# Will this change to a Trainium2 kernel pass its check?

The kernel runs 3 model parts in a row (lintf, moonenc, read2) on the 8 cores of one Trainium2 chip. It is written with Tile and Bass and kept as a source tree under src/, which a build step joins into one file. The check builds it, runs it in the instruction-level simulator with the race detector on, and compares the outputs with a reference. The source before the change passes.

## The change

~~~diff
--- a/src/common/arena.py
+++ b/src/common/arena.py
@@ -18,11 +18,11 @@
     ("hT", [128, 8, 768], BF),
     ("wq", [128, 8, 128], BF), ("wk", [128, 8, 128], BF), ("wv", [128, 8, 128], BF),
     ("qz", [128, 2, 768], BF), ("kT", [128, 768], BF), ("vaug", [128, 6, 2, 65], BF),
-    ("sT0", [128, 1408], BF), ("sT1", [128, 1408], BF),
-    ("elu", [128, 2, 256], F32),
+    ("elu0", [128, 2, 256], F32), ("elu1", [128, 2, 256], F32),
     ("mixn", [128, 6, 128], BF), ("mixT", [128, 768], BF),
     ("in_st", [128, 6, 2, 6], F32), ("in_mv", [128, 6, 2], F32), ("den", [128, 4], F32),
 )
+LINTF_SCORES = rows(LINTF_FRONT["hn0"][0], *((f"sT{g}{h}", [128, 1408], BF) for g in range(2) for h in range(2)))
 LINTF_MID = rows(
     116736,
     ("w_o", [128, 8, 1024], BF),
@@ -36,9 +36,9 @@
 )
 LINTF_OUT = rows(LINTF_MID["h2n"][0], ("y0", [96, 1024], BF))
 MOON_W = {
-    **rows(116736, ("mw_up", [128, 4, 1664], BF), ("m_bdown", [96, 2, 416], BF)),
+    **rows(116736, ("mw_up", [128, 4, 1664], BF), ("m_bdown", [96, 2, 416], BF), ("mw_qkv", [104, 4, 3, 52], BF)),
     **rows(133120, ("mw_o", [52, 8, 416], BF)),
-    **rows(149504, ("mw_down", [128, 13, 416], BF), ("mw_qkv", [104, 4, 3, 52], BF)),
+    **rows(149504, ("mw_down", [128, 13, 416], BF)),
 }
 MOON = rows(
     161792,
@@ -94,9 +94,9 @@
     ("power", [128, 1], F32), ("spare", [128, 1], F32), ("o_st", [96, 2, 6], F32), ("o_mv", [96, 2], F32),
 )
 PLAN = {}
-for part in (LINTF_FRONT, LINTF_MID, LINTF_OUT, CONST, MOON_W, MOON, MOON_LATE, MOON_X, MOON_OUT, TABLE, READ_W, READ):
+for part in (LINTF_FRONT, LINTF_SCORES, LINTF_MID, LINTF_OUT, CONST, MOON_W, MOON, MOON_LATE, MOON_X, MOON_OUT, TABLE, READ_W, READ):
     PLAN.update({k: v for k, v in part.items() if k != "end"})
-assert MOON["end"][0] <= 180224 and MOON_LATE["end"][0] <= 192512 and LINTF_FRONT["end"][0] <= 116736 and CONST["end"][0] <= SIZE, (LINTF_FRONT["end"], CONST["end"])
+assert MOON_W["end"][0] <= 160320 and MOON["end"][0] <= 180224 and MOON_LATE["end"][0] <= 192512 and LINTF_FRONT["end"][0] <= 116736 and CONST["end"][0] <= SIZE, (LINTF_FRONT["end"], CONST["end"])
 def psum(nc):
     return [nc.alloc_psum_tensor(f"pair{k}", [128, 2, 512], F32) for k in range(4)]
 
--- a/src/common/sems.py
+++ b/src/common/sems.py
@@ -5,11 +5,12 @@
     "pe3": "in_s_ps a_sT",
     "pe4": "in_mix a_mix",
     "pe5": "in_mix_tp a_mix_tp",
+    "pe6": "in_warm a_warm s_warm g_warm",
     "dve0": "in_ln o_hn f_y a_rot b_y d_y s_m e_dg",
     "dve1": "in_hT_v o_hT0 m_y0 a_qkT1 s_acc e_out1",
     "dve2": "in_qk a_max",
     "dve3": "in_mixn a_mixn",
-    "dve4": "in_hn",
+    "dve4": "in_hn s_sum",
     "act0": "in_hT_a o_hT1 m_gelu a_qkT0 b_hid s_p e_out0",
     "act1": "in_elu m_y1 a_p s_al",
     "act2": "in_mixT a_mixT s_pT",
--- a/src/lintf/attend.py
+++ b/src/lintf/attend.py
@@ -6,11 +6,13 @@
 def scores(e, g):
     pe, qz, kT = e.pe, e.sb("qz"), e.sb("kT")
     pe.wait_ge(e.sem("in_qk"), g + 1)
+    if g == 0:
+        pe.wait_ge(e.sem("in_v"), 1)
     for h in (0, 1):
-        sT = e.sb(f"sT{h}")
+        sT = e.sb(f"sT{g % 2}{h}")
         for p in range(g + 1):
             u = g * (g + 1) + h * (g + 1) + p
-            ps, left = e.bank(6 + u % 2, [128, 512], F32), e.sem(f"in_s{u % 2}")
+            ps, left = e.bank(4 + u % 2, [128, 512], F32), e.sem(f"in_s{u % 2}")
             if u > 1:
                 pe.wait_ge(left, u // 2)
             for r in (0, 1):
@@ -35,7 +37,7 @@
         pe.wait_ge(e.sem("in_hT_v"), 1)
         pe.wait_ge(e.sem("in_hT_a"), 2)
     for h in (0, 1):
-        sT, units = e.sb(f"sT{h}"), (g + 1) * (g + h + 1)
+        sT, units = e.sb(f"sT{g % 2}{h}"), (g + 1) * (g + h + 1)
         for b in (0, 1):
             pe.wait_ge(e.sem(f"in_s{b}"), (units + 1 - b) // 2)
         for t in (0, 1):
@@ -50,9 +52,11 @@
     v.reciprocal(den[:], den[:]).then_inc(e.sem("in_mixn"), 1)
     v.wait_ge(e.sem("in_mixn"), 3 * g + 2)
     v.tensor_tensor(mixn.rearrange("p t (h d) -> p (t h) d", h=2), ps[:, :, 0:64], den[:].unsqueeze(2).to_broadcast([128, 4, 64]), ALU.mult).then_inc(e.sem("in_mixn"), 1)
-    flat = e.bank(3, [128, 2, 128], BF)
+def turn(e, g):
+    pe, flat, mixn = e.pe, e.bank(3, [128, 2, 128], BF), e.sb("mixn")[:, 2 * g : 2 * g + 2, :]
     pe.wait_ge(e.sem("in_mixn"), 3 * g + 3)
-    pe.wait_ge(e.sem("in_mixT"), g)
+    if g:
+        pe.wait_ge(e.sem("in_mixT"), g)
     pipe.transposes(pe, [(flat[:, t, :], mixn[:, t, :]) for t in (0, 1)], e.sb("ident")[:]).then_inc(e.sem("in_mix_tp"), 1)
     e.act.wait_ge(e.sem("in_mix_tp"), g + 1)
     e.act.copy(e.sb("mixT")[:, 256 * g : 256 * g + 256], flat.rearrange("p t f -> p (t f)")).then_inc(e.sem("in_mixT"), 1)
--- a/src/lintf/front.py
+++ b/src/lintf/front.py
@@ -1,4 +1,4 @@
-from src.common import exchange
+from src.common import exchange, pipe
 from src.lintf import attend, norm_in, project, qkv
 def section(e):
     s, sb = e.sem, e.sb
@@ -13,14 +13,15 @@
         (s("in_v_ps"), 3): [sb("hT")[:], sb("wv")[:]],
         (s("in_xb"), 1): [sb("x_own")[:], sb("row")[:], sb("xb")[:]],
         (s("in_elu"), 6): [sb("vec")[:]],
-        (s("in_qk"), 3): [sb("elu")[:], sb("vec")[:], e.pairs[2][:]],
-        (s("in_v"), 3): [sb("bv")[:], e.pairs[2][:]],
+        (s("in_qk"), 3): [sb("elu0")[:], sb("elu1")[:], sb("vec")[:], e.pairs[0][:], e.pairs[3][:]],
+        (s("in_v"), 3): [sb("bv")[:], e.pairs[0][:], e.pairs[3][:]],
         (s("in_s_ps"), 12): [sb("qz")[:], sb("kT")[:]],
-        (s("in_s0"), 6): [e.pairs[3][:], sb("mask3")[:]], (s("in_s1"), 6): [e.pairs[3][:], sb("mask3")[:]],
-        (s("in_mix"), 3): [sb("sT0")[:], sb("sT1")[:], sb("vaug")[:]],
+        (s("in_s0"), 6): [e.pairs[2][:], sb("mask3")[:]], (s("in_s1"), 6): [e.pairs[2][:], sb("mask3")[:]],
+        (s("in_mix"), 3): [*(sb(f"sT{g}{h}")[:] for g in (0, 1) for h in (0, 1)), sb("vaug")[:]],
         (s("in_mixn"), 9): [sb("den")[:]],
-        (s("in_mix_tp"), 3): [sb("mixn")[:], sb("ident")[:]],
+        (s("in_mix_tp"), 3): [sb("mixn")[:]],
         (s("in_mixT"), 3): [sb("mixT")[:], e.pairs[1][:]],
+        (s("in_warm"), 1): [sb("ident")[:], sb("mask3")[:], e.pairs[3][:]],
     }
     with e.tc.tile_critical(name="lintf_front", done=done):
         e.pool.memset(sb("vaug")[:, :, :, 64:65], 1.0).then_inc(s("in_one"), 1)
@@ -49,16 +50,20 @@
         norm_in.evacuate(e, 2)
         qkv.project(e, 1)
         qkv.soften(e, 1)
-        attend.scores(e, 0)
         qkv.activate(e, 1)
         qkv.project(e, 2)
         qkv.soften(e, 2)
+        attend.scores(e, 0)
+        qkv.activate(e, 2)
+        attend.scores(e, 1)
         attend.mix(e, 0)
-        attend.scores(e, 1)
-        qkv.activate(e, 2)
+        attend.scores(e, 2)
+        attend.turn(e, 0)
         attend.mix(e, 1)
-        attend.scores(e, 2)
+        attend.turn(e, 1)
         attend.mix(e, 2)
+        attend.turn(e, 2)
+        pipe.keep_warm(e.pe, e.bank(7, [128, 384]), sb("ident")[:], sb("mask3")[:].rearrange("p b t -> p (b t)"), 8).then_inc(s("in_warm"), 1)
 def run(e):
     with exchange.meet(e, [e.sb("mix_r")]) as cc:
         section(e)
--- a/src/lintf/mlp.py
+++ b/src/lintf/mlp.py
@@ -28,7 +28,7 @@
         eng = e.act if n else e.dve
         eng.wait_ge(e.sem("m_dn"), d + 1)
         (eng.copy(out, src) if n else eng.tensor_copy(out, src)).then_inc(e.sem(f"m_y{n}"), 1)
-def run(e, early, late, n, units):
+def run(e, loads, n, units):
     s, sb = e.sem, e.sb
     done = {
         (s("m_up"), 8): [sb("h2T_all")[:], sb("w_mup")[:]],
@@ -40,9 +40,7 @@
     with exchange.meet(e, [sb("yr0"), sb("yr1")], sems=2) as cc:
         with e.tc.tile_critical(name="lintf_mlp", done=done):
             e.sp.wait_ge(s("m_up"), 1)
-            n = stream.feed(e, done, early, n)
-            e.sp.wait_ge(s("m_up"), 8)
-            n = stream.feed(e, done, late, n)
+            n = stream.feed(e, done, loads, n)
             up(e)
             down(e)
             table.flips(e, done, *units, banks=[4, 5, 6, 7])
--- a/src/lintf/plan.py
+++ b/src/lintf/plan.py
@@ -13,10 +13,11 @@
 def first(ins):
     x = ins["lintf_x"][:, :].rearrange("(g p k) f -> g p k f", p=128, k=2)
     x = [(f"x{g}", x[g]) for g in range(3)]
-    return [x[0], x[1], *((f"w{n}", _rows(ins[f"lintf_w_{n}"])) for n in "qkv"), x[2]]
+    wq, wk, wv = ((f"w{n}", _rows(ins[f"lintf_w_{n}"])) for n in "qkv")
+    bias = [(f"b{n}", _vec(ins[f"lintf_b_{n}"])) for n in "qk"]
+    return [x[0], x[1], wq, x[2], wk, wv, *bias, ("bv", _bcast(ins["lintf_b_v"], 128))]
 def vectors(ins):
-    i = {k[6:]: v for k, v in ins.items() if k.startswith("lintf_")}
-    return [("ga", _vec(i["g_a"])), ("ba", _vec(i["b_a"])), ("bq", _vec(i["b_q"])), ("bk", _vec(i["b_k"])), ("bv", _bcast(i["b_v"], 128))]
+    return [("ga", _vec(ins["lintf_g_a"])), ("ba", _vec(ins["lintf_b_a"]))]
 def middle(ins):
     i = {k[6:]: v for k, v in ins.items() if k.startswith("lintf_")}
     return [
--- a/src/lintf/qkv.py
+++ b/src/lintf/qkv.py
@@ -3,29 +3,27 @@
 from src.common.arena import F32
 from src.lintf import config as C
 ALU, ACTF = mybir.AluOpType, mybir.ActivationFunctionType
+BANKS = (4, 6, 0)
 def project(e, g):
     pe, hT = e.pe, e.sb("hT")
     tok = slice(256 * g, 256 * g + 256)
-    qk, v = e.bank(4, [128, 2, 256], F32), e.bank(5, [128, 2, 128], F32)
+    qk, v = e.bank(BANKS[g], [128, 2, 256], F32), e.bank(BANKS[g] + 1, [128, 2, 128], F32)
     if g:
         pe.wait_ge(e.sem("in_hT_v"), g)
-        pe.wait_ge(e.sem("in_qk"), g)
     pe.wait_ge(e.sem("in_hT_a"), g + 1)
     for n, w in enumerate(("wq", "wk")):
         last = pipe.accumulate(pe, qk[:, n, :], [(e.sb(w)[:, c, :], hT[:, c, tok]) for c in range(C.KC)])
     last.then_inc(e.sem("in_qk_ps"), 1)
-    if g:
-        pe.wait_ge(e.sem("in_v"), g)
     for t in (0, 1):
         rows = slice(256 * g + 128 * t, 256 * g + 128 * t + 128)
         last = pipe.accumulate(pe, v[:, t, :], [(hT[:, c, rows], e.sb("wv")[:, c, :]) for c in range(C.KC)])
     last.then_inc(e.sem("in_v_ps"), 1)
 def soften(e, g):
-    a, vec, elu, qk = e.act, e.sb("vec"), e.sb("elu"), e.bank(4, [128, 2, 256], F32)
+    a, vec, elu, qk = e.act, e.sb("vec"), e.sb(f"elu{g % 2}"), e.bank(BANKS[g], [128, 2, 256], F32)
     a.wait_ge(e.sem("in_qk_ps"), g + 1)
-    if g:
-        a.wait_ge(e.sem("in_qk"), g)
-    else:
+    if g == 2:
+        a.wait_ge(e.sem("in_qk"), 1)
+    elif g == 0:
         a.wait_ge(e.sem("in_vec"), 2)
     for n in (0, 1):
         last = a.activation(elu[:, n, :], qk[:, n, :], ACTF.Relu, bias=vec[:, C.NBQ + n : C.NBQ + n + 1], scale=-1.0)
@@ -33,8 +31,8 @@
     a.wait_ge(e.sem("in_elu"), 2 * g + 1)
     a.activation(elu[:], elu[:], ACTF.Exp, scale=-1.0).then_inc(e.sem("in_elu"), 1)
 def activate(e, g):
-    v, vec, elu, tok = e.dve, e.sb("vec"), e.sb("elu"), slice(256 * g, 256 * g + 256)
-    qk, ps_v = e.bank(4, [128, 2, 256], F32), e.bank(5, [128, 2, 2, 64], F32)
+    v, vec, elu, tok = e.dve, e.sb("vec"), e.sb(f"elu{g % 2}"), slice(256 * g, 256 * g + 256)
+    qk, ps_v = e.bank(BANKS[g], [128, 2, 256], F32), e.bank(BANKS[g] + 1, [128, 2, 2, 64], F32)
     v.wait_ge(e.sem("in_v_ps"), g + 1)
     if g == 0:
         v.wait_ge(e.sem("in_vec"), 2)
--- a/src/moonenc/layer.py
+++ b/src/moonenc/layer.py
@@ -1,5 +1,5 @@
 from concourse import mybir
-from src.common import evac, exchange, stream
+from src.common import evac, exchange, pipe, stream
 from src.moonenc import attend, config as C, mlp, norm, qkv
 from src.read2 import table
 ACTF = mybir.ActivationFunctionType
@@ -15,8 +15,9 @@
         (s("a_p"), tiles): [e.pairs[1][:], e.pairs[2][:]],
         (s("a_mix"), tiles): [sb("m_vaug")[:], *(sb(f"m_pT{k}")[:] for k in range(3))],
         (s("a_mixn"), 4): [sb("m_inv")[:]],
-        (s("a_mix_tp"), 2): [sb("m_mixn")[:], sb("ident")[:]],
+        (s("a_mix_tp"), 2): [sb("m_mixn")[:]],
         (s("a_mixT"), 2): [sb("m_mixT")[:], e.pairs[3][:]],
+        (s("a_warm"), 1): [sb("ident")[:], sb("mask3")[:], e.pairs[1][:]],
         (s("a_spare"), 1): [sb("spare")[:], sb("power")[:]],
     }
     with exchange.meet(e, [sb("m_mix_r")]) as cc:
@@ -39,12 +40,13 @@
                     attend.finish(e, 0)
             attend.mix(e, tiles - 1)
             attend.finish(e, 1)
+            pipe.keep_warm(e.pe, e.bank(2, [128, 384]), sb("ident")[:], sb("mask3")[:].rearrange("p b t -> p (b t)"), 6).then_inc(s("a_warm"), 1)
             evac.table(e, ACTF.Gelu_apprx_tanh).then_inc(s("a_spare"), 1)
             if units[1]:
                 table.flips(e, done, *units, banks=[0, 1])
         exchange.scatter(cc, sb("m_mix_r")[:], sb("m_mixT")[:], "R p (S t) -> S p R t", block=True)
     return n
-def block(e, layer, x, loads, n, units):
+def block(e, layer, x, loads, n, units, y0_all=None):
     s, sb, last = e.sem, e.sb, layer == C.LAYERS - 1
     out = sb("m_y") if last else sb("m_x")
     got = sb("y1_all") if last else sb("m_hT_all")
@@ -61,7 +63,9 @@
     done[(s("b_spare"), 1)] = [sb("spare")[:], sb("power")[:]]
     if not last:
         done[(s("b_ln"), chain)] += [sb("m_x")[:], sb("m_ga")[:], sb("m_hT")[:]]
-    with exchange.meet(e, [got]) as cc:
+    with exchange.meet(e, [got] if y0_all is None else [got, y0_all], sems=2) as cc:
+        if y0_all is not None:
+            exchange.gather(cc, y0_all[:, :], sb("y0")[:], "R p c -> S (R p) c", slot=1)
         with e.tc.tile_critical(name="moon_block", done=done):
             e.sp.wait_ge(s("b_o"), 1)
             n = stream.feed(e, done, loads, n)
--- a/src/moonenc/plan.py
+++ b/src/moonenc/plan.py
@@ -6,9 +6,10 @@
         *((f"m_{n}", i[n][:, :].rearrange("(n p) d -> p n d", p=128)) for n in ("cos", "sin")),
         *((f"m_{n.replace('_', '')}", i[n][:, :].rearrange("l (p c) -> p l c", c=4)) for n in ("g_a", "g_m")),
     ]
-def attention(ins, layer):
-    out = [("mw_qkv", ins[f"moonenc_w_{n}"][layer].rearrange("(p c) e -> p c e", c=4), lambda t, k=k: t[:, :, k, :]) for k, n in enumerate("qkv")]
-    return [*out, ("mw_o", ins["moonenc_w_o"][layer].rearrange("(r p) n -> p r n", p=52))]
+def qkv(ins, layer):
+    return [("mw_qkv", ins[f"moonenc_w_{n}"][layer].rearrange("(p c) e -> p c e", c=4), lambda t, k=k: t[:, :, k, :]) for k, n in enumerate("qkv")]
+def out(ins, layer):
+    return [("mw_o", ins["moonenc_w_o"][layer].rearrange("(r p) n -> p r n", p=52))]
 def up(ins, layer):
     return [
         ("mw_up", ins["moonenc_w_up"][layer].rearrange("(p c) n -> p c n", c=4), lambda t: t[:104]),
--- a/src/read2/gate.py
+++ b/src/read2/gate.py
@@ -39,7 +39,8 @@
         (s("g_in"), 2): [sb("y1_all")[:]],
         (s("g_n"), 4): [sb("r_x")[:], sb("r_sq")[:], sb("r_ss")[:], sb("r_gm")[:], sb("power")[:]],
         (s("g_t"), 2): [sb("r_h")[:], e.pairs[0][:]],
-        (s("g_h"), 6): [sb("r_hT6")[:], sb("r_gu")[:], sb("r_a")[:], sb("r_hid")[:], sb("r_hidT")[:], sb("ident")[:], e.pairs[0][:], e.pairs[1][:]],
+        (s("g_h"), 6): [sb("r_hT6")[:], sb("r_gu")[:], sb("r_a")[:], sb("r_hid")[:], sb("r_hidT")[:], e.pairs[0][:], e.pairs[1][:]],
+        (s("g_warm"), 1): [sb("ident")[:], sb("mask3")[:], e.pairs[2][:]],
     }
     with e.tc.tile_critical(name="read_gate", done=done):
         intake(e)
@@ -48,4 +49,5 @@
         norm.rms(e, sb("r_x")[:], sb("r_h")[:], sb("r_gm")[:], 0, s("g_n"))
         flip(e)
         hidden(e)
+        pipe.keep_warm(e.pe, e.bank(4, [128, 384]), sb("ident")[:], sb("mask3")[:].rearrange("p b t -> p (b t)"), 10).then_inc(s("g_warm"), 1)
 
--- a/src/read2/readout.py
+++ b/src/read2/readout.py
@@ -32,6 +32,16 @@
     a.activation(e.sb(f"r_p{g % 2}")[:], ps, ACTF.Exp, bias=nm, accum_out=e.sb("r_s")[:, g : g + 1]).then_inc(e.sem("s_p"), 1)
     if g:
         a.activation(e.sb("r_al")[:, g : g + 1], _max(e, g - 1), ACTF.Exp, bias=nm).then_inc(e.sem("s_al"), 1)
+def total(e, g):
+    v, l, s = e.dve, e.sb("r_l"), e.sem("s_sum")
+    out, own = e.sb("r_ml")[:, 1:2] if g == LAST else l[:, g : g + 1], e.sb("r_s")[:, g : g + 1]
+    v.wait_ge(e.sem("s_p"), g + 1)
+    if g:
+        v.wait_ge(e.sem("s_al"), g)
+        v.wait_ge(s, g)
+        v.scalar_tensor_tensor(out, l[:, g - 1 : g], e.sb("r_al")[:, g : g + 1], own, ALU.mult, ALU.add).then_inc(s, 1)
+    else:
+        v.tensor_copy(out, own).then_inc(s, 1)
 def turn(e, g):
     ps, p = e.bank(4 + g % 2, [128, 8, 128], BF), e.sb(f"r_p{g % 2}")
     e.pe.wait_ge(e.sem("s_p"), g + 1)
@@ -45,7 +55,7 @@
 def gather(e, g):
     e.pe.wait_ge(e.sem("s_pT"), g + 1)
     if g:
-        e.pe.wait_ge(e.sem("s_acc"), 3 * g)
+        e.pe.wait_ge(e.sem("s_acc"), 2 * g)
     halves = [e.bank(6 + n, [128, C.HALF]) for n in (0, 1)]
     for b in range(8):
         for n in (0, 1):
@@ -53,34 +63,30 @@
             last = e.pe.matmul(halves[n], e.sb(f"r_pT{g % 2}")[:, b, :], rows, start=b == 0, stop=b == 7)
     last.then_inc(e.sem("s_o"), 1)
 def add(e, g):
-    v, acc, l, s = e.dve, e.sb("r_acc"), e.sb("r_l"), e.sem("s_acc")
+    v, acc, s = e.dve, e.sb("r_acc"), e.sem("s_acc")
     out = e.sb("r_send") if g == LAST else acc
-    total = e.sb("r_ml")[:, 1:2] if g == LAST else l[:, g : g + 1]
     v.wait_ge(e.sem("s_o"), g + 1)
     if g:
-        v.wait_ge(e.sem("s_al"), g)
-        v.wait_ge(s, 3 * g)
+        v.wait_ge(s, 2 * g)
     for n in (0, 1):
         ps, cols = e.bank(6 + n, [128, C.HALF]), slice(C.HALF * n, C.HALF * n + C.HALF)
         if g:
             v.scalar_tensor_tensor(out[:, cols], acc[:, cols], e.sb("r_al")[:, g : g + 1], ps, ALU.mult, ALU.add).then_inc(s, 1)
         else:
             v.tensor_copy(out[:, cols], ps).then_inc(s, 1)
-    if g:
-        v.scalar_tensor_tensor(total, l[:, g - 1 : g], e.sb("r_al")[:, g : g + 1], e.sb("r_s")[:, g : g + 1], ALU.mult, ALU.add).then_inc(s, 1)
-    else:
-        v.tensor_copy(total, e.sb("r_s")[:, 0:1]).then_inc(s, 1)
 def section(e):
     s, sb, n = e.sem, e.sb, C.GROUPS
     done = {
+        (s("s_sum"), n): [sb("r_ml")[:], sb("r_l")[:], sb("r_s")[:]],
         (s("s_l"), n): [sb("r_hT")[:], *(sb(f"tabT{k}")[:] for k in range(12))],
         (s("s_m"), 3 * n): [sb("r_m")[:], sb("r_fin")[:]],
-        (s("s_p"), n): [e.pairs[0][:], e.pairs[1][:], sb("r_nm")[:], sb("r_s")[:]],
-        (s("s_al"), n - 1): [sb("r_m")[:], sb("r_nm")[:], sb("r_al")[:]],
-        (s("s_t"), n): [sb("r_p0")[:], sb("r_p1")[:], sb("ident")[:]],
+        (s("s_p"), n): [e.pairs[0][:], e.pairs[1][:], sb("r_nm")[:]],
+        (s("s_al"), n - 1): [sb("r_m")[:], sb("r_nm")[:]],
+        (s("s_t"), n): [sb("r_p0")[:], sb("r_p1")[:]],
         (s("s_pT"), n): [e.pairs[2][:]],
         (s("s_o"), n): [sb("r_pT0")[:], sb("r_pT1")[:], *(sb(f"tab{k}")[:] for k in range(12))],
-        (s("s_acc"), 3 * n): [sb("r_acc")[:], sb("r_l")[:], sb("r_al")[:], sb("r_s")[:], sb("r_send")[:], sb("r_ml")[:], e.pairs[3][:]],
+        (s("s_acc"), 2 * n): [sb("r_acc")[:], sb("r_al")[:], sb("r_send")[:], e.pairs[3][:]],
+        (s("s_warm"), 1): [sb("ident")[:], sb("mask3")[:], e.pairs[2][:]],
     }
     with e.tc.tile_critical(name="read_out", done=done):
         logits(e, 0)
@@ -95,6 +101,9 @@
                 turn(e, g + 1)
             if g + 2 < n:
                 weights(e, g + 2)
+            total(e, g)
             gather(e, g)
             add(e, g)
+        e.pe.wait_ge(s("s_pT"), n)
+        pipe.keep_warm(e.pe, e.bank(4, [128, 384]), sb("ident")[:], sb("mask3")[:].rearrange("p b t -> p (b t)"), 20).then_inc(s("s_warm"), 1)
 
--- a/src/schedule.py
+++ b/src/schedule.py
@@ -1,5 +1,5 @@
 from concourse import bass, mybir
-from src.common import arena, consts, exchange, stream
+from src.common import arena, consts, stream
 from src.common.env import Env
 from src.lintf import front, mlp, plan as lintf, project
 from src.moonenc import handover, layer, plan as moonenc
@@ -18,15 +18,13 @@
         n = stream.section(e, table[:4], n, "load_table")
         front.run(e)
         n = project.run(e, [*lintf.late(ins), *table[4:8]], n, (0, 8))
-        n = mlp.run(e, [*moonenc.up(ins, 0), *moonenc.bias(ins), *table[8:10]], [*moonenc.attention(ins, 0), *moonenc.down(ins, 0)], n, (8, 7))
+        n = mlp.run(e, [*moonenc.up(ins, 0), *moonenc.bias(ins), *moonenc.qkv(ins, 0), *table[8:10]], n, (8, 7))
         handover.run(e, (15, 5))
         consts.moon(e)
-        n = layer.attention(e, [*table[10:12], *read2.down(ins)[1:]], n, (20, 4))
-        with exchange.meet(e, [y0_all]) as cc:
-            exchange.gather(cc, y0_all[:, :], e.sb("y0")[:], "R p c -> S (R p) c")
-        n = layer.block(e, 0, e.sb("y0"), moonenc.attention(ins, 1), n, (24, 6))
-        n = layer.attention(e, [*moonenc.up(ins, 1), *moonenc.down(ins, 1), *read2.gate(ins), *read2.down(ins)[:1], *read2.gains(ins)], n, (30, 0))
-        n = layer.block(e, 1, e.sb("m_x"), [], n, (30, 0))
+        n = layer.attention(e, [*moonenc.out(ins, 0), *moonenc.down(ins, 0), *table[10:12], *read2.down(ins)[1:]], n, (20, 4))
+        n = layer.block(e, 0, e.sb("y0"), [*moonenc.qkv(ins, 1), *read2.gains(ins)], n, (24, 6), y0_all)
+        n = layer.attention(e, [*moonenc.out(ins, 1), *moonenc.up(ins, 1), *moonenc.down(ins, 1)], n, (30, 0))
+        n = layer.block(e, 1, e.sb("m_x"), [*read2.gate(ins), *read2.down(ins)[:1]], n, (30, 0))
         read2_run.before(e)
         nc.sync.dma_start(outs[0][:, :], y0_all[:, :])
         nc.sync.dma_start(outs[1][:, :].rearrange("(r p) f -> p r f", p=96), e.sb("y1_all")[:])
~~~

## Review

The diff moves the score tiles to LINTF_SCORES at the offset of hn0, drops sT0 and sT1 from LINTF_FRONT, and moves mw_qkv. This look at src/common/arena.py, the first hunk's file, asks which tiles lie at those offsets and what PLAN does with them.

~~~text
$ cat -n src/common/arena.py | sed -n '1,75p'
1	from concourse import mybir
2	BF, F32 = mybir.dt.bfloat16, mybir.dt.float32
3	SIZE = 212480
4	def rows(at, *specs):
5	    out = {}
6	    for name, shape, dtype in specs:
7	        n = 2 if dtype is BF else 4
8	        for d in shape[1:]:
9	            n *= d
10	        out[name] = (at, shape, dtype)
11	        at += n + 31 & ~31
12	    out["end"] = (at, None, None)
13	    return out
14	LINTF_FRONT = rows(
15	    55296,
16	    *((f"x{g}", [128, 2, 1024], BF) for g in range(3)),
17	    *((f"hn{i}", [128, 1024], BF) for i in range(6)),
18	    ("hT", [128, 8, 768], BF),
19	    ("wq", [128, 8, 128], BF), ("wk", [128, 8, 128], BF), ("wv", [128, 8, 128], BF),
20	    ("qz", [128, 2, 768], BF), ("kT", [128, 768], BF), ("vaug", [128, 6, 2, 65], BF),
21	    ("sT0", [128, 1408], BF), ("sT1", [128, 1408], BF),
22	    ("elu", [128, 2, 256], F32),
23	    ("mixn", [128, 6, 128], BF), ("mixT", [128, 768], BF),
24	    ("in_st", [128, 6, 2, 6], F32), ("in_mv", [128, 6, 2], F32), ("den", [128, 4], F32),
25	)
26	LINTF_MID = rows(
27	    116736,
28	    ("w_o", [128, 8, 1024], BF),
29	    ("w_mup", [128, 8, 512], BF), ("w_mdown", [128, 4, 1024], BF),
30	    ("h2T_all", [128, 8, 8, 96], BF), ("hidT", [128, 4, 768], BF),
31	    ("yT0", [128, 8, 4, 96], BF), ("yT1", [128, 8, 4, 96], BF),
32	    ("yr0", [128, 8, 4, 96], BF), ("yr1", [128, 8, 4, 96], BF),
33	    ("mix_r", [128, 8, 96], BF),
34	    ("x_own", [96, 1024], BF), ("row", [96, 1024], BF), ("xb", [96, 1024], F32), ("res", [96, 1024], F32),
35	    ("h2n", [96, 1024], BF), ("h2T", [128, 8, 96], BF),
36	)
37	LINTF_OUT = rows(LINTF_MID["h2n"][0], ("y0", [96, 1024], BF))
38	MOON_W = {
39	    **rows(116736, ("mw_up", [128, 4, 1664], BF), ("m_bdown", [96, 2, 416], BF)),
40	    **rows(133120, ("mw_o", [52, 8, 416], BF)),
41	    **rows(149504, ("mw_down", [128, 13, 416], BF), ("mw_qkv", [104, 4, 3, 52], BF)),
42	}
43	MOON = rows(
44	    161792,
45	    ("m_n", [96, 416], BF), ("m_hT", [104, 4, 96], BF), ("m_hT_all", [104, 4, 768], BF),
46	    ("m_qk", [128, 6, 2, 52], BF), ("m_rot", [128, 8, 3, 2, 16], F32),
47	    ("m_qkT", [128, 2, 768], BF), ("m_vaug", [128, 6, 53], BF), ("m_negm", [128, 6], BF), ("m_inv", [128, 6], F32),
48	    ("r_gm", [128, 576], BF), ("r_go", [128, 576], BF),
49	)
50	MOON_LATE = rows(
51	    180224,
52	    *((f"m_pT{k}", [128, 768], BF) for k in range(3)),
53	    ("m_mixn", [128, 6, 52], BF), ("m_mixT", [52, 768], BF), ("m_mix_r", [52, 8, 96], BF),
54	    ("m_hid", [128, 13, 96], BF), ("m_h2T", [128, 4, 96], BF),
55	)
56	MOON_X = rows(192512, ("m_x", [96, 416], F32), ("m_xb", [96, 416], F32))
57	MOON_OUT = rows(161792 + 832 + 768, ("y1_all", [96, 8, 416], BF), ("m_y", [96, 416], BF))
58	TABLE = {
59	    **rows(0, *((f"tab{k}", [128, 4, 576], BF) for k in range(12))),
60	    **rows(55296, *((f"tabT{k}", [128, 5, 512], BF) for k in range(12))),
61	}
62	READ_W = {
63	    **rows(139776, ("r_wd1", [96, 8, 576], BF)),
64	    **rows(196096, ("r_wd0", [96, 8, 576], BF), ("r_gu", [96, 6, 2, 192], BF)),
65	}
66	READ = {
67	    **rows(
68	        170880,
69	        ("r_x", [128, 576], BF), ("r_h", [128, 576], BF), ("r_hT6", [96, 6, 128], BF), ("r_a", [128, 192], F32),
70	        ("r_hid", [128, 192], BF), ("r_hidT", [96, 2, 128], BF), ("r_ss", [128, 2], F32),
71	    ),
72	    **rows(
73	        116736,
74	        *((f"r_p{k}", [128, 1024], BF) for k in range(2)), *((f"r_pT{k}", [128, 8, 128], BF) for k in range(2)),
75	        ("r_acc", [128, 576], F32), ("r_h2", [128, 576], BF), ("r_hT", [128, 5, 128], BF),
~~~

With rows() of lines 4-13, hn0 lies at 55296+3*4096=67584 and four tiles of 2816 end at 78848, under hn5's end at 79872 before hT; mw_qkv ends at 131712+1248=132960, under mw_o at 133120. Hazards: sT over hn0-hn5 and tabT2-tabT4, PSUM banks 4-7 and 0-1, elu reuse, in_s counts with scores ahead of mix. In src/lintf/attend.py, which the diff changes, who writes and reads sT and the in_s pair?

~~~text
$ cat -n src/lintf/attend.py | sed -n '1,62p'
1	from concourse import mybir
2	from src.common import pipe
3	from src.common.arena import BF, F32
4	from src.lintf import config as C
5	ALU = mybir.AluOpType
6	def scores(e, g):
7	    pe, qz, kT = e.pe, e.sb("qz"), e.sb("kT")
8	    pe.wait_ge(e.sem("in_qk"), g + 1)
9	    for h in (0, 1):
10	        sT = e.sb(f"sT{h}")
11	        for p in range(g + 1):
12	            u = g * (g + 1) + h * (g + 1) + p
13	            ps, left = e.bank(6 + u % 2, [128, 512], F32), e.sem(f"in_s{u % 2}")
14	            if u > 1:
15	                pe.wait_ge(left, u // 2)
16	            for r in (0, 1):
17	                first = r if p == g else 0
18	                at = (256 * r) if p < g or r == 0 else 256
19	                keys, tok = slice(256 * p + 128 * r, 256 * p + 128 * r + 128), slice(256 * g + 128 * first, 256 * g + 256)
20	                last = pe.matmul(ps[:, at : at + 256 - 128 * first], kT[:, keys], qz[:, h, tok], start=True, stop=True)
21	            last.then_inc(e.sem("in_s_ps"), 1)
22	            if p < g:
23	                e.act.wait_ge(e.sem("in_s_ps"), u + 1)
24	                e.act.copy(sT[:, 512 * p : 512 * p + 512], ps).then_inc(left, 1)
25	            else:
26	                e.dve.wait_ge(e.sem("in_s_ps"), u + 1)
27	                e.dve.tensor_tensor(sT[:, 512 * g : 512 * g + 384], ps[:, 0:384], e.sb("mask3")[:].rearrange("p b t -> p (b t)"), ALU.mult).then_inc(left, 1)
28	def mix(e, g):
29	    pe, v, vaug = e.pe, e.dve, e.sb("vaug")
30	    ps = e.bank(2, [128, 4, 65], F32)
31	    pe.wait_ge(e.sem("in_v"), g + 1)
32	    if g:
33	        pe.wait_ge(e.sem("in_mixn"), 3 * g)
34	    else:
35	        pe.wait_ge(e.sem("in_hT_v"), 1)
36	        pe.wait_ge(e.sem("in_hT_a"), 2)
37	    for h in (0, 1):
38	        sT, units = e.sb(f"sT{h}"), (g + 1) * (g + h + 1)
39	        for b in (0, 1):
40	            pe.wait_ge(e.sem(f"in_s{b}"), (units + 1 - b) // 2)
41	        for t in (0, 1):
42	            blocks = [sT[:, 256 * i + 128 * t : 256 * i + 128 * t + 128] for i in range(2 * g)]
43	            blocks += [sT[:, 512 * g + 128 * (r + t) : 512 * g + 128 * (r + t) + 128] for r in range(t + 1)]
44	            last = pipe.accumulate(pe, ps[:, 2 * t + h, :], [(s, vaug[:, i, h, :]) for i, s in enumerate(blocks)])
45	    last.then_inc(e.sem("in_mix"), 1)
46	    den, mixn = e.sb("den"), e.sb("mixn")[:, 2 * g : 2 * g + 2, :]
47	    v.wait_ge(e.sem("in_mix"), g + 1)
48	    v.tensor_scalar_add(den[:], ps[:, :, 64], C.DEN).then_inc(e.sem("in_mixn"), 1)
49	    v.wait_ge(e.sem("in_mixn"), 3 * g + 1)
50	    v.reciprocal(den[:], den[:]).then_inc(e.sem("in_mixn"), 1)
51	    v.wait_ge(e.sem("in_mixn"), 3 * g + 2)
52	    v.tensor_tensor(mixn.rearrange("p t (h d) -> p (t h) d", h=2), ps[:, :, 0:64], den[:].unsqueeze(2).to_broadcast([128, 4, 64]), ALU.mult).then_inc(e.sem("in_mixn"), 1)
53	    flat = e.bank(3, [128, 2, 128], BF)
54	    pe.wait_ge(e.sem("in_mixn"), 3 * g + 3)
55	    pe.wait_ge(e.sem("in_mixT"), g)
56	    pipe.transposes(pe, [(flat[:, t, :], mixn[:, t, :]) for t in (0, 1)], e.sb("ident")[:]).then_inc(e.sem("in_mix_tp"), 1)
57	    e.act.wait_ge(e.sem("in_mix_tp"), g + 1)
58	    e.act.copy(e.sb("mixT")[:, 256 * g : 256 * g + 256], flat.rearrange("p t f -> p (t f)")).then_inc(e.sem("in_mixT"), 1)
~~~

PE matmuls fill the banks; ACT (p<g) and DVE (p==g) evacuate into sT with in_s0 or in_s1, and PE waits u//2 before unit u, so increments per semaphore are in sequence. Mix on PE reads sT. Open: banks 4-5 reused after in_qk and in_v. In src/lintf/qkv.py, a file of the diff, which instruction increments in_qk, in_v and in_elu?

~~~text
$ cat -n src/lintf/qkv.py | sed -n '1,60p'
1	from concourse import mybir
2	from src.common import pipe
3	from src.common.arena import F32
4	from src.lintf import config as C
5	ALU, ACTF = mybir.AluOpType, mybir.ActivationFunctionType
6	def project(e, g):
7	    pe, hT = e.pe, e.sb("hT")
8	    tok = slice(256 * g, 256 * g + 256)
9	    qk, v = e.bank(4, [128, 2, 256], F32), e.bank(5, [128, 2, 128], F32)
10	    if g:
11	        pe.wait_ge(e.sem("in_hT_v"), g)
12	        pe.wait_ge(e.sem("in_qk"), g)
13	    pe.wait_ge(e.sem("in_hT_a"), g + 1)
14	    for n, w in enumerate(("wq", "wk")):
15	        last = pipe.accumulate(pe, qk[:, n, :], [(e.sb(w)[:, c, :], hT[:, c, tok]) for c in range(C.KC)])
16	    last.then_inc(e.sem("in_qk_ps"), 1)
17	    if g:
18	        pe.wait_ge(e.sem("in_v"), g)
19	    for t in (0, 1):
20	        rows = slice(256 * g + 128 * t, 256 * g + 128 * t + 128)
21	        last = pipe.accumulate(pe, v[:, t, :], [(hT[:, c, rows], e.sb("wv")[:, c, :]) for c in range(C.KC)])
22	    last.then_inc(e.sem("in_v_ps"), 1)
23	def soften(e, g):
24	    a, vec, elu, qk = e.act, e.sb("vec"), e.sb("elu"), e.bank(4, [128, 2, 256], F32)
25	    a.wait_ge(e.sem("in_qk_ps"), g + 1)
26	    if g:
27	        a.wait_ge(e.sem("in_qk"), g)
28	    else:
29	        a.wait_ge(e.sem("in_vec"), 2)
30	    for n in (0, 1):
31	        last = a.activation(elu[:, n, :], qk[:, n, :], ACTF.Relu, bias=vec[:, C.NBQ + n : C.NBQ + n + 1], scale=-1.0)
32	    last.then_inc(e.sem("in_elu"), 1)
33	    a.wait_ge(e.sem("in_elu"), 2 * g + 1)
34	    a.activation(elu[:], elu[:], ACTF.Exp, scale=-1.0).then_inc(e.sem("in_elu"), 1)
35	def activate(e, g):
36	    v, vec, elu, tok = e.dve, e.sb("vec"), e.sb("elu"), slice(256 * g, 256 * g + 256)
37	    qk, ps_v = e.bank(4, [128, 2, 256], F32), e.bank(5, [128, 2, 2, 64], F32)
38	    v.wait_ge(e.sem("in_v_ps"), g + 1)
39	    if g == 0:
40	        v.wait_ge(e.sem("in_vec"), 2)
41	    bias = e.sb("bv")[:].rearrange("p (h d) -> p h d", h=2).unsqueeze(1).to_broadcast([128, 2, 2, 64])
42	    v.tensor_tensor(e.sb("vaug")[:, 2 * g : 2 * g + 2, :, 0:64], ps_v, bias, ALU.add).then_inc(e.sem("in_v"), 1)
43	    v.wait_ge(e.sem("in_elu"), 2 * g + 2)
44	    for n, rows, out in ((0, slice(0, 64), e.sb("qz")[0:64, 0, tok]), (0, slice(64, 128), e.sb("qz")[64:128, 1, tok]), (1, slice(0, 128), e.sb("kT")[:, tok])):
45	        last = v.scalar_tensor_tensor(out, qk[rows, n, :], vec[rows, C.BQ1 + n : C.BQ1 + n + 1], elu[rows, n, :], ALU.add, ALU.max)
46	    last.then_inc(e.sem("in_qk"), 1)
~~~

The diff places project(1) in banks 6-7 and project(2) in banks 0-1 and lays sT over hn0-hn5. This grep over src/lintf/norm_in.py, whose evacuate stands in the front.py hunk, asks which banks and hn tiles it uses and which waits and increments of in_hT_v and in_hT_a stand there.

~~~text
$ grep -rnE . src/lintf/norm_in.py
1:from src.common import evac, norms, pipe
2:from src.common.arena import BF
3:from src.lintf import config as C
4:def vectors(e, part):
5:    p, vec, vec2 = e.pool, e.sb("vec"), e.sb("vec2")
6:    if part == 1:
7:        for k, name in enumerate(("bq", "bk")):
8:            p.tensor_scalar_add(vec[:, C.BQ1 + k : C.BQ1 + k + 1], e.sb(name)[:], 1.0)
9:            last = p.tensor_scalar_mul(vec[:, C.NBQ + k : C.NBQ + k + 1], e.sb(name)[:], -1.0)
10:    else:
11:        for name, out, at in ((("ga", vec, C.GA), ("ba", vec, C.BA)), (("gm", vec2, C.GM), ("bm", vec2, C.BM), ("bup", vec2, C.BUP)))[part // 2]:
12:            last = p.tensor_copy(out[:, at : at + e.sb(name).shape[1]], e.sb(name)[:])
13:    last.then_inc(e.sem("in_vec"), 1)
14:def stats(e, i):
15:    norms.moments(e.dve, e.sb(f"x{i // 2}")[:, i % 2, :], e.sb("in_st")[:, i], e.sb("in_mv")[:, i], e.sem("in_ln"), 2 * i)
16:    e.pool.wait_ge(e.sem("in_ln"), 2 * i + 2)
17:    norms.rstd(e.pool, e.sb("in_mv")[:, i], C.EPS, e.sb("power")[:], e.sem("in_rstd"), 2 * i)
18:def normalize(e, i):
19:    e.dve.wait_ge(e.sem("in_rstd"), 2 * i + 2)
20:    norms.normalize(e.dve, e.sb(f"hn{i}")[:], e.sb(f"x{i // 2}")[:, i % 2, :], e.sb("in_mv")[:, i]).then_inc(e.sem("in_hn"), 1)
21:def flip(e, g):
22:    pe, ident, bank = e.pe, e.sb("ident"), 2 * (g % 2)
23:    halves = [e.bank(bank + b, [128, 4, 256], BF) for b in (0, 1)]
24:    if g == 2:
25:        pe.wait_ge(e.sem("in_hT_a"), 1)
26:    for t in (0, 1):
27:        i = 2 * g + t
28:        pe.wait_ge(e.sem("in_hn"), i + 1)
29:        src = e.sb(f"hn{i}")
30:        for b in (0, 1):
31:            last = pipe.transposes(pe, [(halves[b][:, c, 128 * t : 128 * t + 128], src[:, 4 * b + c :: 8]) for c in range(4)], ident[:])
32:    last.then_inc(e.sem("in_tp"), 1)
33:def evacuate(e, g):
34:    vec, hT, bank = e.sb("vec"), e.sb("hT"), 2 * (g % 2)
35:    for eng in (e.dve, e.act):
36:        eng.wait_ge(e.sem("in_tp"), g + 1)
37:        if g == 0:
38:            eng.wait_ge(e.sem("in_vec"), 1)
39:    for b in (0, 1):
40:        on_dve = b == 0 and g > 0
(47 lines in all)
~~~

In_qk is incremented by DVE after its last read of qk and elu, in_v by DVE after its read of the v bank, in_elu by ACT; vectors() has pool read bq and bk. norm_in.flip uses banks 0-3 with two groups on banks 0-1; its evacuation end was cut. This look at src/lintf/front.py asks the emission order and how the moved bq, bk and bv reach their readers.

~~~text
$ cat -n src/lintf/front.py | sed -n '1,66p'
1	from src.common import exchange
2	from src.lintf import attend, norm_in, project, qkv
3	def section(e):
4	    s, sb = e.sem, e.sb
5	    done = {
6	        (s("in_vec"), 3): [sb(n)[:] for n in ("ga", "ba", "gm", "bm", "bq", "bk", "bup", "vec2")],
7	        (s("in_ln"), 12): [sb("in_st")[:]],
8	        (s("in_rstd"), 12): [sb("power")[:]],
9	        (s("in_hn"), 6): [sb("in_mv")[:], *(sb(f"x{g}")[:] for g in range(3))],
10	        (s("in_tp"), 3): [sb(f"hn{i}")[:] for i in range(6)],
11	        (s("in_hT_v"), 2): [e.pairs[0][:], sb("vec")[:]], (s("in_hT_a"), 3): [e.pairs[0][:], sb("vec")[:]],
12	        (s("in_qk_ps"), 3): [sb("wq")[:], sb("wk")[:]],
13	        (s("in_v_ps"), 3): [sb("hT")[:], sb("wv")[:]],
14	        (s("in_xb"), 1): [sb("x_own")[:], sb("row")[:], sb("xb")[:]],
15	        (s("in_elu"), 6): [sb("vec")[:]],
16	        (s("in_qk"), 3): [sb("elu")[:], sb("vec")[:], e.pairs[2][:]],
17	        (s("in_v"), 3): [sb("bv")[:], e.pairs[2][:]],
18	        (s("in_s_ps"), 12): [sb("qz")[:], sb("kT")[:]],
19	        (s("in_s0"), 6): [e.pairs[3][:], sb("mask3")[:]], (s("in_s1"), 6): [e.pairs[3][:], sb("mask3")[:]],
20	        (s("in_mix"), 3): [sb("sT0")[:], sb("sT1")[:], sb("vaug")[:]],
21	        (s("in_mixn"), 9): [sb("den")[:]],
22	        (s("in_mix_tp"), 3): [sb("mixn")[:], sb("ident")[:]],
23	        (s("in_mixT"), 3): [sb("mixT")[:], e.pairs[1][:]],
24	    }
25	    with e.tc.tile_critical(name="lintf_front", done=done):
26	        e.pool.memset(sb("vaug")[:, :, :, 64:65], 1.0).then_inc(s("in_one"), 1)
27	        e.pool.memset(sb("qz")[:], 0.0).then_inc(s("in_one"), 1)
28	        for eng in (e.pe, e.dve):
29	            eng.wait_ge(s("in_one"), 2)
30	        norm_in.stats(e, 0)
31	        norm_in.stats(e, 1)
32	        norm_in.vectors(e, 0)
33	        for i in range(2, 6):
34	            norm_in.normalize(e, i - 2)
35	            norm_in.stats(e, i)
36	        norm_in.normalize(e, 4)
37	        norm_in.normalize(e, 5)
38	        norm_in.vectors(e, 1)
39	        norm_in.vectors(e, 2)
40	        project.prepare(e)
41	        norm_in.flip(e, 0)
42	        norm_in.evacuate(e, 0)
43	        norm_in.flip(e, 1)
44	        norm_in.evacuate(e, 1)
45	        qkv.project(e, 0)
46	        qkv.soften(e, 0)
47	        qkv.activate(e, 0)
48	        norm_in.flip(e, 2)
49	        norm_in.evacuate(e, 2)
50	        qkv.project(e, 1)
51	        qkv.soften(e, 1)
52	        attend.scores(e, 0)
53	        qkv.activate(e, 1)
54	        qkv.project(e, 2)
55	        qkv.soften(e, 2)
56	        attend.mix(e, 0)
57	        attend.scores(e, 1)
58	        qkv.activate(e, 2)
59	        attend.mix(e, 1)
60	        attend.scores(e, 2)
61	        attend.mix(e, 2)
62	def run(e):
63	    with exchange.meet(e, [e.sb("mix_r")]) as cc:
64	        section(e)
65	        exchange.scatter(cc, e.sb("mix_r")[:], e.sb("mixT")[:], "R p (S t) -> S p R t")
~~~

The listing of src/lintf/norm_in.py stopped at line 40 of 47. Project(2) takes banks 0-1 that flip(2) fills. Lines 38-47 are to show which engine evacuates each half and with what increments of in_hT_v and in_hT_a.

~~~text
$ cat -n src/lintf/norm_in.py | sed -n '33,47p'
33	def evacuate(e, g):
34	    vec, hT, bank = e.sb("vec"), e.sb("hT"), 2 * (g % 2)
35	    for eng in (e.dve, e.act):
36	        eng.wait_ge(e.sem("in_tp"), g + 1)
37	        if g == 0:
38	            eng.wait_ge(e.sem("in_vec"), 1)
39	    for b in (0, 1):
40	        on_dve = b == 0 and g > 0
41	        src, fn = e.bank(bank + b, [128, 4, 256], BF), evac.affine_v if on_dve else evac.affine_a
42	        for c in range(4):
43	            k = 4 * b + c
44	            out = hT[:, k, 256 * g : 256 * g + 256].rearrange("f (p k) -> f k p", k=2)
45	            last = fn(e.dve if on_dve else e.act, out, src[:, c, :].rearrange("f (k p) -> f k p", k=2), vec[:, C.GA + k : C.GA + k + 1], vec[:, C.BA + k : C.BA + k + 1])
46	        if on_dve or b == 1:
47	            last.then_inc(e.sem("in_hT_v" if on_dve else "in_hT_a"), 1)
~~~

The diff calls pipe.keep_warm in four sections and puts new semaphore names into the pe6 and dve4 chains of sems.py. This grep over src/common/pipe.py asks how keep_warm issues its matmuls, how e.sem and e.bank resolve names, and how done and stream.feed treat loads.

~~~text
$ grep -rnE . src/common/pipe.py
1:def accumulate(pe, out, pairs, begun=None):
2:    pairs = list(pairs)
3:    for k, (lhsT, rhs) in enumerate(pairs):
4:        last = pe.matmul(out, lhsT, rhs, start=k == 0, stop=k == len(pairs) - 1)
5:        if k == 0 and begun is not None:
6:            last.then_inc(begun, 1)
7:    return last
8:def keep_warm(pe, out, ident, rhs, n):
9:    for _ in range(n):
10:        last = pe.matmul(out, ident, rhs, start=True, stop=True)
11:    return last
12:def transposes(pe, blocks, ident):
13:    for out, src in blocks:
14:        n = src.shape[0]
15:        last = pe.transpose(out, src, ident[:n, :n])
16:    return last
~~~

Evacuate(2) increments in_hT_v and in_hT_a after the last reads of banks 0-1, and flip(2) precedes scores on PE, so the order of banks 0-1 and of hn holds inside front. Loads and done entries were not explained. In src/common/env.py, imported in the schedule hunk: what do sb, sem and bank do with overlapping tiles and shared semaphores?

~~~text
$ grep -rnE . src/common/env.py
1:from src.common import arena, sems
2:class Env:
3:    def __init__(self, tc, ins, outs):
4:        self.tc, self.nc, self.ins, self.outs = tc, tc.nc, ins, outs
5:        nc = tc.nc
6:        self.pe, self.act, self.dve, self.pool, self.sp = nc.tensor, nc.scalar, nc.vector, nc.gpsimd, nc.sync
7:        self.base, self.placed, self.sems = nc.sbuf_base + 31 & ~31, {}, {}
8:        self.pairs = arena.psum(nc)
9:    def sb(self, name):
10:        if name not in self.placed:
11:            offset, shape, dtype = arena.PLAN[name]
12:            self.placed[name] = self.nc.alloc_sbuf_tensor_at(name, shape, dtype, offset=self.base + offset)
13:        return self.placed[name]
14:    def sem(self, name):
15:        name = sems.OF.get(name, name)
16:        if name not in self.sems:
17:            self.sems[name] = self.tc.alloc_semaphore(name)
18:        return self.sems[name]
19:    def bank(self, k, shape, dtype=arena.F32):
20:        pair = self.pairs[k // 2][:] if dtype is arena.F32 else self.pairs[k // 2][:].bitcast(dtype)
21:        n = 1
22:        for d in shape[1:]:
23:            n *= d
24:        flat = pair.rearrange("p b f -> p (b f)")
25:        start = (k % 2) * (flat.shape[1] // 2)
26:        ap = flat[: shape[0], start : start + n]
27:        if len(shape) == 2:
28:            return ap
29:        names = "abcd"[: len(shape) - 1]
30:        return ap.rearrange(f"p ({' '.join(names)}) -> p {' '.join(names)}", **dict(zip(names, shape[1:])))
~~~

Env places raw tensors at PLAN offsets and maps chained names to one semaphore; inside front the order of sT after hn is looked for in the printed waits and in each engine's own order. Open: mask3 read by keep_warm in moon and read2, and the gather that shares meet with block. Where does src/ place and use mask3, and where are the diff's meet, sems and slot handled?

~~~text
$ grep -rnE 'mask3|slot|def meet|def gather|sems=|CONST = |^    [0-9]{5,6},|y0_all|"ident"' src
src/schedule.py:10:    y0_all = nc.dram_tensor("y0_all", [768, 1024], arena.BF)
src/schedule.py:25:        with exchange.meet(e, [y0_all]) as cc:
src/schedule.py:26:            exchange.gather(cc, y0_all[:, :], e.sb("y0")[:], "R p c -> S (R p) c")
src/schedule.py:31:        nc.sync.dma_start(outs[0][:, :], y0_all[:, :])
src/common/arena.py:15:    55296,
src/common/arena.py:27:    116736,
src/common/arena.py:44:    161792,
src/common/arena.py:51:    180224,
src/common/arena.py:86:CONST = rows(
src/common/arena.py:88:    ("ident", [128, 128], BF), ("mask3", [128, 3, 128], BF),
src/common/consts.py:4:    ident, mask, s = e.sb("ident"), e.sb("mask3"), e.sem("const")
src/common/exchange.py:2:def meet(e, outs, sems=1, ins=()):
src/common/exchange.py:3:    return e.tc.collective(replica_groups=ALL, shared_outs=[o[:] for o in outs], shared_ins=list(ins), sems=sems)
src/common/exchange.py:4:def gather(cc, out, src, pattern, slot=0):
src/common/exchange.py:5:    n = cc.remote_dma_broadcast_einops(out, src, remote_sem=cc.sems[slot], repeat=pattern)
src/common/exchange.py:6:    cc.wait_inc(cc.sems[slot], n, acquire=[out])
src/common/exchange.py:7:def scatter(cc, out, src, pattern, slot=0, block=False):
src/common/exchange.py:8:    n = cc.remote_dma_broadcast_einops(out, src, remote_sem=cc.sems[slot], rearrange=pattern)
src/common/exchange.py:9:    cc.wait_inc(cc.sems[slot], n, acquire=[out], block_collective=block)
src/moonenc/norm.py:15:    pipe.transposes(e.pe, [(ps[:, c, :], rows[:, c::4]) for c in range(C.KC)], e.sb("ident")[:]).then_inc(sem, 1)
src/moonenc/layer.py:18:        (s("a_mix_tp"), 2): [sb("m_mixn")[:], sb("ident")[:]],
src/moonenc/layer.py:54:        (s("b_ln"), chain): [x[:], sb("m_st")[:], sb("m_mv")[:], sb("m_n")[:], sb("m_gm")[:], e.pairs[0][:], sb("ident")[:]],
src/moonenc/layer.py:83:def gather_features(cc, e):
src/moonenc/attend.py:19:    pe, qkT, ident = e.pe, e.sb("m_qkT"), e.sb("ident")
src/moonenc/attend.py:46:    pipe.transposes(e.pe, [(flat[:, t, :], rows[:, t, :]) for t in range(3)], e.sb("ident")[:]).then_inc(e.sem("a_mix_tp"), 1)
src/moonenc/qkv.py:32:    pipe.transposes(e.pe, blocks, e.sb("ident")[:]).then_inc(e.sem("a_qk_tp"), 1)
src/read2/down.py:19:    pipe.transposes(e.pe, blocks, e.sb("ident")[:]).then_inc(e.sem("d_t"), 1)
src/read2/down.py:29:        (s("d_t"), 2): [sb("r_h2")[:], sb("r_hT")[:], sb("ident")[:], e.pairs[1][:]],
src/read2/readout.py:40:    pipe.transposes(e.pe, [(ps[:, b, :], p[:, 128 * b : 128 * b + 128]) for b in range(8)], e.sb("ident")[:]).then_inc(e.sem("s_t"), 1)
src/read2/readout.py:45:def gather(e, g):
src/read2/readout.py:80:        (s("s_t"), n): [sb("r_p0")[:], sb("r_p1")[:], sb("ident")[:]],
src/read2/merge.py:12:        (s("e_ps"), 2): [sb("r_o")[:], *(d[:] for d in dg), sb("ident")[:]],
src/read2/merge.py:27:            v.tensor_scalar(dg[r][:], sb("ident")[:], w[:, r : r + 1], fin[:, 3:4], ALU.mult, ALU.mult).then_inc(s("e_dg"), 1)
src/read2/gate.py:17:    pipe.transposes(e.pe, [(ps[:, c, :], e.sb("r_h")[:, c::6]) for c in range(C.KC6)], e.sb("ident")[:]).then_inc(e.sem("g_t"), 1)
src/read2/gate.py:33:    pipe.transposes(e.pe, [(flat[:, m, :], hid[:, 96 * m : 96 * m + 96]) for m in (0, 1)], e.sb("ident")[:]).then_inc(s, 1)
src/read2/gate.py:42:        (s("g_h"), 6): [sb("r_hT6")[:], sb("r_gu")[:], sb("r_a")[:], sb("r_hid")[:], sb("r_hidT")[:], sb("ident")[:], e.pairs[0][:], e.pairs[1][:]],
src/read2/run.py:11:    with exchange.meet(e, [sb("r_o"), sb("r_mls")], sems=2) as cc:
src/read2/run.py:13:        exchange.gather(cc, sb("r_mls")[:], sb("r_ml")[:], "R p k -> S p R k", slot=1)
src/read2/table.py:17:    done[(s("t_ps"), count)] = [e.sb("ident")[:], *(e.sb(f"tab{k}")[:] for k in sorted(pieces))]
src/read2/table.py:24:        pipe.transposes(e.pe, blocks, e.sb("ident")[:]).then_inc(s("t_ps"), 1)
(49 lines in all)
~~~

The part of the list shown names mask3 in arena.py and consts.py, and no moon or read2 line of it names mask3; the gather goes through slot 1 of a collective. Line 86 of src/common/arena.py opens CONST. Does mask3's place keep clear of the later tiles, so that keep_warm in attention, gate and readout still reads it?

~~~text
$ cat -n src/common/arena.py | sed -n '67,104p'
67	    **rows(
68	        170880,
69	        ("r_x", [128, 576], BF), ("r_h", [128, 576], BF), ("r_hT6", [96, 6, 128], BF), ("r_a", [128, 192], F32),
70	        ("r_hid", [128, 192], BF), ("r_hidT", [96, 2, 128], BF), ("r_ss", [128, 2], F32),
71	    ),
72	    **rows(
73	        116736,
74	        *((f"r_p{k}", [128, 1024], BF) for k in range(2)), *((f"r_pT{k}", [128, 8, 128], BF) for k in range(2)),
75	        ("r_acc", [128, 576], F32), ("r_h2", [128, 576], BF), ("r_hT", [128, 5, 128], BF),
76	    ),
77	    **rows(149504, ("r_o", [128, 8, 576], BF), ("r_send", [128, 576], BF)),
78	    **rows(
79	        180224,
80	        ("r_hidT_all", [96, 8, 2, 128], BF), *((f"r_dg{k}", [128, 128], BF) for k in range(8)), ("r_out", [128, 576], BF),
81	        ("r_sq", [128, 576], F32), ("r_m", [128, 6], F32), ("r_nm", [128, 6], F32), ("r_al", [128, 6], F32), ("r_s", [128, 6], F32),
82	        ("r_l", [128, 6], F32), ("r_ml", [128, 2], F32), ("r_mls", [128, 8, 2], F32), ("r_w", [128, 8], F32), ("r_wl", [128, 8], F32), ("r_fin", [128, 4], F32),
83	        ("r_y", [128, 576], F32),
84	    ),
85	}
86	CONST = rows(
87	    LINTF_MID["end"][0],
88	    ("ident", [128, 128], BF), ("mask3", [128, 3, 128], BF),
89	    ("ga", [128, 8], BF), ("ba", [128, 8], BF), ("gm", [128, 8], BF), ("bm", [128, 8], BF),
90	    ("bq", [128, 1], BF), ("bk", [128, 1], BF), ("bup", [128, 4], BF), ("bv", [128, 128], BF),
91	    ("vec", [128, 20], F32), ("vec2", [128, 20], F32),
92	    ("m_cos", [128, 6, 16], BF), ("m_sin", [128, 6, 16], BF), ("m_ga", [104, 2, 4], BF), ("m_gm", [104, 2, 4], BF),
93	    ("m_st", [96, 1, 6], F32), ("m_mv", [96, 2], F32),
94	    ("power", [128, 1], F32), ("spare", [128, 1], F32), ("o_st", [96, 2, 6], F32), ("o_mv", [96, 2], F32),
95	)
96	PLAN = {}
97	for part in (LINTF_FRONT, LINTF_MID, LINTF_OUT, CONST, MOON_W, MOON, MOON_LATE, MOON_X, MOON_OUT, TABLE, READ_W, READ):
98	    PLAN.update({k: v for k, v in part.items() if k != "end"})
99	assert MOON["end"][0] <= 180224 and MOON_LATE["end"][0] <= 192512 and LINTF_FRONT["end"][0] <= 116736 and CONST["end"][0] <= SIZE, (LINTF_FRONT["end"], CONST["end"])
100	def psum(nc):
101	    return [nc.alloc_psum_tensor(f"pair{k}", [128, 2, 512], F32) for k in range(4)]
~~~

CONST starts at LINTF_MID's end, 116736+93184=209920 summed over lines 28-35, where r_gu also ends (196096+9216+4608), so mask3 stays clear of it. The diff moves loads between sections through stream.feed. In src/common/stream.py, how are queues, counts n and done entries made for each load?

~~~text
$ grep -rnE . src/common/stream.py
1:RING = 16
2:def feed(e, done, loads, first, queue=None):
3:    for k, (name, src, *view) in enumerate(loads, first):
4:        sem, dst = e.sem(f"ring{k % RING}"), e.sb(name)
5:        assert (sem, 16) not in done, f"{name}: more than {RING} loads in a section"
6:        done[(sem, 16)] = [dst[:]]
7:        (queue or e.sp).dma_start(view[0](dst) if view else dst[:], src).then_inc(sem, 16)
8:    return first + len(loads)
9:def section(e, loads, first, label, queue=None):
10:    done = {}
11:    with e.tc.tile_critical(name=label, done=done):
12:        return feed(e, done, loads, first, queue)
~~~

Feed gives each load ring semaphore k modulo 16 and asserts against a second use in one section; the lists changed by the diff take new counts. Ring indices and sections for first and vectors were not shown. In src/schedule.py, the diff's last file, which sections, queues and start indices carry them, and what stands before front.run?

~~~text
$ cat -n src/schedule.py | sed -n '1,36p'
1	from concourse import bass, mybir
2	from src.common import arena, consts, exchange, stream
3	from src.common.env import Env
4	from src.lintf import front, mlp, plan as lintf, project
5	from src.moonenc import handover, layer, plan as moonenc
6	from src.read2 import plan as read2, run as read2_run
7	def run(tc, ins, outs):
8	    e = Env(tc, ins, outs)
9	    nc, table = tc.nc, read2.table(ins)
10	    y0_all = nc.dram_tensor("y0_all", [768, 1024], arena.BF)
11	    with nc.sbuf_tensor("arena", [128, arena.SIZE], mybir.dt.uint8), tc.manual_schedule():
12	        consts.build(e)
13	        n = stream.section(e, lintf.first(ins), 0, "load_first")
14	        n = stream.section(e, lintf.vectors(ins), n, "load_vectors", e.act)
15	        own = nc.sync.partition_id() * 96
16	        nc.sync.dma_start(e.sb("x_own")[:], ins["lintf_x"][bass.ds(own, 96), :])
17	        n = stream.section(e, [*lintf.middle(ins), *moonenc.small(ins)], n, "load_middle")
18	        n = stream.section(e, table[:4], n, "load_table")
19	        front.run(e)
20	        n = project.run(e, [*lintf.late(ins), *table[4:8]], n, (0, 8))
21	        n = mlp.run(e, [*moonenc.up(ins, 0), *moonenc.bias(ins), *table[8:10]], [*moonenc.attention(ins, 0), *moonenc.down(ins, 0)], n, (8, 7))
22	        handover.run(e, (15, 5))
23	        consts.moon(e)
24	        n = layer.attention(e, [*table[10:12], *read2.down(ins)[1:]], n, (20, 4))
25	        with exchange.meet(e, [y0_all]) as cc:
26	            exchange.gather(cc, y0_all[:, :], e.sb("y0")[:], "R p c -> S (R p) c")
27	        n = layer.block(e, 0, e.sb("y0"), moonenc.attention(ins, 1), n, (24, 6))
28	        n = layer.attention(e, [*moonenc.up(ins, 1), *moonenc.down(ins, 1), *read2.gate(ins), *read2.down(ins)[:1], *read2.gains(ins)], n, (30, 0))
29	        n = layer.block(e, 1, e.sb("m_x"), [], n, (30, 0))
30	        read2_run.before(e)
31	        nc.sync.dma_start(outs[0][:, :], y0_all[:, :])
32	        nc.sync.dma_start(outs[1][:, :].rearrange("(r p) f -> p r f", p=96), e.sb("y1_all")[:])
33	        read2_run.after(e)
34	        nc.sync.dma_start(outs[2][:, :], e.sb("r_out")[:])
~~~

First and vectors went from 6+5 to 9+2 loads, so ring indices from load_middle up to mlp.run are unchanged, and load_first and load_vectors stand before front.run. The moon and read2 sections and the exchange of y0_all inside block were not opened in full and are weighed as open. Does the check agree that the reordered front is safe?

## Verdict

1. The change lays four sT tiles over hn0-hn5 (67584 to 78848), moves PSUM banks, runs scores one group ahead of mix, adds warm matmuls and moves loads. 2. sT over hn: attend.py 21-27 writes only after in_s_ps, whose matmuls follow flip(2), the last hn reader in front, on PE. 3. sT00 and sT01 reuse: scores(2) stands after mix(0) on PE, so its in_s_ps increments follow those reads; scores(1) uses sT10 and sT11. 4. Counts: in_s0 gets units 0,2,4,6,8,10 and in_s1 the odd ones, from DVE and ACT, but PE waits u//2 before each unit from u = 2 on (lines 14-15), so they come in sequence; mix (38-40) needs 1, 3 and at most 6, reached or already passed. 5. Banks: scores take 4-5 after in_qk and in_v (qkv.py 42, 46); project(2) takes 0-1 after in_hT_v 2 and in_hT_a 3. elu0 returns after in_qk 1. 6. Order: emission order satisfies every front wait that was read, so no cycle. 7. mask3 lies past 209920, where r_gu ends; mw_qkv ends at 132960, under mw_o. First and vectors together still make 11 loads, so the ring indices from load_middle up to mlp.run stay. 8. Open: the y0_all gather with slot 1 inside block, and warm banks in attention, gate and readout, whose code was not opened; each likely holds. The in_s counts weigh most and come out ordered.

Forecast: passes.

## The check

~~~text
tile_stack_lintf_moonenc_read2.py: 37 modules, 1272 lines
Relative error of output 0 in the simulator: 3.109e-03
Relative error of output 1 in the simulator: 3.564e-03
Relative error of output 2 in the simulator: 8.972e-03
1 passed
~~~

## What the pass rests on

The run agreed: the changed front passes, with errors up to 8.972e-03. The choice of two sT buffers by g%2 in attend.py carries scores(1) ahead of mix(0). Unsettled for a forecast: in lib/concourse, where does the race detector raise RaceCondition or SemaphoreRace, and does a stub text tell what a wait acquires?

~~~text
$ grep -rnE 'RaceCondition|SemaphoreRace|race_detect|vector clock|happens.before' lib/concourse
(library or docs, not printed)
~~~

That grep leaves open what a wait acquires. With sT index g//2 in place of g%2, scores(1) and mix(0) share sT00 and sT01 while every tile stays in use. Does the run report a race or wrong values?

In attend.py the buffer choice g % 2 lets scores(1) fill sT1h while sT0h still holds group 0 for mix(0), which now comes later on PE. With g // 2, group 1 writes the buffers of group 0. For h=1, mix(0) waits for one increment of each in_s semaphore, already passed, so nothing it waits for orders the ACT copy of unit 4 against its reads of sT01. The race detector should report a data race; if it does not, group 0 takes group 1's scores and output 0 is wrong.

~~~diff
--- a/src/lintf/attend.py
+++ b/src/lintf/attend.py
@@ -9,7 +9,7 @@
     if g == 0:
         pe.wait_ge(e.sem("in_v"), 1)
     for h in (0, 1):
-        sT = e.sb(f"sT{g % 2}{h}")
+        sT = e.sb(f"sT{g // 2}{h}")
         for p in range(g + 1):
             u = g * (g + 1) + h * (g + 1) + p
             ps, left = e.bank(4 + u % 2, [128, 512], F32), e.sem(f"in_s{u % 2}")
@@ -37,7 +37,7 @@
         pe.wait_ge(e.sem("in_hT_v"), 1)
         pe.wait_ge(e.sem("in_hT_a"), 2)
     for h in (0, 1):
-        sT, units = e.sb(f"sT{g % 2}{h}"), (g + 1) * (g + h + 1)
+        sT, units = e.sb(f"sT{g // 2}{h}"), (g + 1) * (g + h + 1)
         for b in (0, 1):
             pe.wait_ge(e.sem(f"in_s{b}"), (units + 1 - b) // 2)
         for t in (0, 1):
~~~

The build succeeds; the simulator stops with a RaceCondition on sT01 between the ACT copy of unit 4 in scores(1), line 26, and the PE matmul read in mix(0).

~~~text
tile_stack_lintf_moonenc_read2.py: 37 modules, 1272 lines
E   concourse.bass_interp.WorkerRaceCondition: Worker process crashed during simulation: 1 (exit code 1), 2 (exit code 1), 3 (exit code 1), 4 (exit code 1), 5 (exit code 1), 6 (exit code 1), 7 (exit code 1), 8 (exit code 1)
E   Worker 1 raised bass_rust.RaceCondition: Single-core race (core 0)
E   READ(timed_kernel/sT01_221) without proper synchronization with prior op WRITE(timed_kernel/sT01_221) which is Activation instruction #29, but this READ is only synchronized with Activation instructions through #28.
E   Prior Instruction I-553 : ACT TensorCopy wait:S[pe3]>=5 out=[dt.bfloat16@timed_kernel/sT01_221_set:[[1408, 128], [1, 512]]] in=[dt.float32@pair2_set:[[1024, 128], [1, 512]]]  update:S[in_s0]++1 layer=timed_kernel
E   Current Instruction I-569 :  PE Matmult wait:S[in_s1]>=1 out=[dt.float32@pair1_set+65:[[1024, 128], [1, 65]]] in=[dt.bfloat16@timed_kernel/vaug_224_set+65:[[780, 128], [1, 65]], dt.bfloat16@timed_kernel/sT01_221_set:[[1408, 128], [1, 128]]] start_tensor_calc=True stop_tensor_calc=True tile_size=(128, 128) tile_position=(0, 0)  layer=timed_kernel
E   Prior WRITE AP: PhysicalAccessPattern(ap=[[1408, 128], [1, 512]], offset=0, dtype=dt.bfloat16, dynamic_ap_info=None, memref='timed_kernel/sT01_221', memsetref='timed_kernel/sT01_221_set', shape_register=None, bass_ap=None)
E   Current READ AP: PhysicalAccessPattern(ap=[[1408, 128], [1, 128]], offset=0, dtype=dt.bfloat16, dynamic_ap_info=None, memref='timed_kernel/sT01_221', memsetref='timed_kernel/sT01_221_set', shape_register=None, bass_ap=None)
E   Shadow view of prior WRITE:402
E   Shadow view of current READ:415
E   Prior Instruction Traceback:
E     File "test_sim_stack_lintf_moonenc_read2.py", line 1161, in test_tile_stack_lintf_moonenc_read2
E       _rtest()
E     File "test_sim_stack_lintf_moonenc_read2.py", line 867, in test_tile_stack_lintf_moonenc_read2
E       _ret = tile_stack_lintf_moonenc_read2_kernel(tc, ins, outs)
E     File "src/main.py:8, in tile_stack_lintf_moonenc_read2_kernel
E       schedule__run(tc, ins, outs)
E     File "src/schedule.py:19, in schedule__run
E       lintf_front__run(e)
E     File "src/lintf/front.py:69, in lintf_front__run
E       lintf_front__section(e)
E     File "src/lintf/front.py:58, in lintf_front__section
E       lintf_attend__scores(e, 1)
E     File "src/lintf/attend.py:26, in lintf_attend__scores
E       e.act.copy(sT[:, 512 * p : 512 * p + 512], ps).then_inc(left, 1)
E   Current Instruction Traceback:
E     File "test_sim_stack_lintf_moonenc_read2.py", line 1161, in test_tile_stack_lintf_moonenc_read2
E       _rtest()
E     File "test_sim_stack_lintf_moonenc_read2.py", line 867, in test_tile_stack_lintf_moonenc_read2
E       _ret = tile_stack_lintf_moonenc_read2_kernel(tc, ins, outs)
E     File "src/main.py:8, in tile_stack_lintf_moonenc_read2_kernel
E       schedule__run(tc, ins, outs)
E     File "src/schedule.py:19, in schedule__run
E       lintf_front__run(e)
E     File "src/lintf/front.py:69, in lintf_front__run
E       lintf_front__section(e)
E     File "src/lintf/front.py:59, in lintf_front__section
E       lintf_attend__mix(e, 0)
E     File "src/lintf/attend.py:46, in lintf_attend__mix
E       last = common_pipe__accumulate(pe, ps[:, 2 * t + h, :], [(s, vaug[:, i, h, :]) for i, s in enumerate(blocks)])
E     File "src/common/pipe.py:4, in common_pipe__accumulate
E       last = pe.matmul(out, lhsT, rhs, start=k == 0, stop=k == len(pairs) - 1)
E   caused by RuntimeError: in instruction I-569: OpDebugInfo(OpDebugInfoData { op_name: None, tensorizer_id: None, filename: Some("tile_stack_lintf_moonenc_read2.py"), lineno: Some(208), bass_funcname: Some("common_pipe__accumulate"), kernel_name: Some("test_tile_stack_lintf_moonenc_read2:timed_kernel"), 
E   (The other workers' errors are in this exception's `raised`, and on stderr.)
1 failed
~~~

## Why

In src/lintf/attend.py the changed kernel picks sT by g % 2, so scores(1), now ahead of mix(0) on PE, fills sT10 and sT11, and mix(0) reads sT00 and sT01. Scores(2) returns to sT00 and sT01, but its matmuls stand behind mix(0) on PE, and ACT and DVE evacuate only after waiting on in_s_ps for them. That kernel passed. With g // 2 the run ended in a RaceCondition on sT01: the ACT copy waiting for pe3 >= 5, unit 4 of scores(1), against a PE read in mix(0). The runs do not isolate the overlay on hn0-hn5, the moved banks or the moved loads.

In these runs sT held where mix's reads stood on PE ahead of the score matmuls for the tile's next fill, and failed, on sT01, where those matmuls stood ahead of the reads.

Read before the verdict: src/common/arena.py:1-75, src/lintf/attend.py:1-62, src/lintf/qkv.py:1-60, src/lintf/front.py:1-66, src/lintf/norm_in.py:33-47, src/common/arena.py:67-104, src/schedule.py:1-36.
